# Will this change to a Trainium2 kernel pass its check?

The kernel runs 3 model parts in a row (nemotron, olmoe, olmo) on the 8 cores of one Trainium2 chip. It is written with Tile and Bass and kept as a source tree under src/, which a build step joins into one file. The check builds it, runs it in the instruction-level simulator with the race detector on, and compares the outputs with a reference. The source before the change passes.

## The change

~~~diff
--- a/src/common/order.py
+++ b/src/common/order.py
@@ -1,8 +1,5 @@
 from concourse import mybir
-NOSYNC = mybir.DependencyInfo(mybir.DependencyClass.NoSync, mybir.DependencyReason.DATA)
 SYNC = mybir.DependencyInfo(mybir.DependencyClass.Sync, mybir.DependencyReason.DATA)
 def wait_for(tc, inst, earlier, why):
     tc.add_manual_dep(inst, earlier.ins.name, SYNC, reason=why)
-def queue_behind(tc, inst, earlier, why):
-    tc.add_manual_dep(inst, earlier.name, NOSYNC, reason=why)
 
--- a/src/common/outputs.py
+++ b/src/common/outputs.py
@@ -1,7 +1,7 @@
 from src.common.evac import copy
 from src.common.kinds import N_CORES
-from src.common.order import queue_behind
 from src.common.transpose import transpose
+PACKET = 2048
 def natural(P, y, nat, bank):
     ps = P.bank(bank)
     rows, parts, tiles = ps.shape[0:3]
@@ -12,8 +12,6 @@
 def send(P, name, nat):
     dst = P.hbm[name][:, :].rearrange("(h p) (r e) -> p r h e", h=nat.shape[1], r=N_CORES)
     P.exchange.gather(dst, nat[:], "R p h e -> S p R h e")
-def store(P, name, index, engine, behind=None):
-    dma = engine.dma_start(out=P.outs[index][:, :], in_=P.hbm[name][:, :])
-    if behind is not None:
-        queue_behind(P.tc, dma.ins, behind, "the store fills the stream's rest")
+def store(P, name, index):
+    P.nc.scalar.dma_start(out=P.outs[index][:, :], in_=P.hbm[name][:, :], max_dma_last_dim=PACKET)
 
--- a/src/common/stream.py
+++ b/src/common/stream.py
@@ -32,12 +32,10 @@
     def run(self, until, after=None):
         done, count = {}, [0] * DEPTH
         with self.tc.tile_critical(name=f"loads_{until}", done=done):
-            section = self.tc.active_crit_inst
             if after is not None:
-                wait_for(self.tc, section, after, "the stream rests while the cores exchange")
+                wait_for(self.tc, self.tc.active_crit_inst, after, "the stream rests while the cores exchange")
             while not self.tiles or self.last != until:
                 self._issue(done, count)
-        return section
     @property
     def last(self):
         return self.loads[self.issued - 1].name
--- a/src/schedule.py
+++ b/src/schedule.py
@@ -116,7 +116,8 @@
     e_experts.step(P, 1)
     load("e_d3_1")
     e_experts.step(P, 2)
-    outputs.store(P, "y0", 0, P.nc.sync, behind=load("o_qkv3"))
+    outputs.store(P, "y0", 0)
+    load("o_qkv3")
     e_experts.step(P, 3)
     e_experts.finish(P)
     load("o_k1", after=sent())
@@ -137,7 +138,7 @@
     o_attention.weights(P)
     load("o_d3")
     outputs.send(P, "y1", tile("e_y1n"))
-    outputs.store(P, "y1", 1, P.nc.scalar)
+    outputs.store(P, "y1", 1)
     o_attention.mix(P)
     warm.spin(P, 16)
     enter("o_oproj")
~~~

## Review

The diff drops queue_behind, moves the y0 store from P.nc.sync to P.nc.scalar, and adds max_dma_last_dim=PACKET. Starting from those names: which lines of src/ still use queue_behind, NOSYNC or the section value, and which lines issue DMAs and on which engine?

~~~text
$ grep -rnE 'queue_behind|NOSYNC|dma_start|max_dma_last_dim|active_crit_inst|wait_for|outputs\.|P\.exchange|P\.outs|P\.hbm|PACKET' src
src/nemotron/down.py:23:        P.exchange.scatter(yr[:, i], sends[i][:], "R p S t -> S p R t")
src/nemotron/stats.py:15:    P.exchange.gather(every[:], mine[:], "R p k t -> S (R p) k t")
src/nemotron/intake.py:13:        nc.scalar.dma_start(out=gb[:, i, :], in_=P.ins[f"nemotron_{name}"].rearrange("(p j) -> p j", j=c.KT))
src/nemotron/intake.py:14:    nc.sync.dma_start(out=P.tile("n_xa")[:], in_=x[0 : c.TA, :])
src/nemotron/intake.py:15:    nc.sync.dma_start(out=P.tile("n_xb")[:], in_=x[c.TA : c.T, :])
src/nemotron/tables.py:13:                nc.scalar.dma_start(out=tab[:, i, half * h : (half + 1) * h], in_=P.ins[f"nemotron_{src}"][rows, :])
src/nemotron/tables.py:16:    nc.gpsimd.dma_start(out=P.tile("n_own_a")[:], in_=x[0 : c.TA, bass.ds(pid * c.OWN, c.OWN)])
src/nemotron/tables.py:17:    nc.gpsimd.dma_start(out=P.tile("n_own_b")[:], in_=x[c.TA : c.T, bass.ds(pid * c.OWN, c.OWN)])
src/nemotron/tables.py:19:    nc.scalar.dma_start(out=rows[0 : c.KT, :], in_=P.ins["nemotron_g_m"].rearrange("(j p) -> j p", p=128))
src/nemotron/tables.py:20:    nc.scalar.dma_start(out=rows[c.KT :, :], in_=P.ins["nemotron_b_m"].rearrange("(j p) -> j p", p=128))
src/nemotron/tables.py:22:    nc.gpsimd.dma_start(out=P.tile("n_rows_own")[:], in_=own[bass.ds(pid * c.OWN_T, c.OWN_T), :])
src/nemotron/close.py:16:    P.exchange.gather(x[:], y0[:, :, 0 : NEXT_TOKENS], "R p i t -> S p R i t")
src/nemotron/attention.py:73:        P.exchange.gather(P.tile("n_mix")[:, h], P.tile("n_mixs")[:, h, :], "R p t -> S p R t")
src/nemotron/oproj.py:23:                P.exchange.gather(dst[:, i, :, 0 : c.T], xs[:, i, :], "R p t -> S p R t")
src/schedule.py:44:        P.exchange = Exchange(tc)
src/schedule.py:46:        P.hbm = {f"y{i}": nc.dram_tensor(f"y{i}_all", list(outs[i].shape), BF16, addr_space="Shared") for i in range(2)}
src/schedule.py:57:    enter, load, tile, sent = P.arena.enter, P.stream.run, P.tile, P.exchange.sent
src/schedule.py:68:    P.exchange.open([tile("n_mix"), tile("n_xg"), tile("n_sts")], 3 + 3 + 1)
src/schedule.py:82:    P.exchange.open([tile("n_yr"), tile("e_x")], 3 + 1)
src/schedule.py:91:    enter, load, tile, sent = P.arena.enter, P.stream.run, P.tile, P.exchange.sent
src/schedule.py:94:    outputs.natural(P, tile("n_y0"), tile("n_y0n"), "n_nat")
src/schedule.py:96:    P.exchange.open([*map(tile, ("e_ssqs", "e_mix", "e_xm", "e_mss")), P.hbm["y0"]], 5)
src/schedule.py:109:    outputs.send(P, "y0", tile("n_y0n"))
src/schedule.py:115:    P.exchange.open([*map(tile, ("e_yr", "o_x", "o_ssqs", "o_mix", "o_yall")), P.hbm["y1"]], 6)
src/schedule.py:119:    outputs.store(P, "y0", 0, P.nc.sync, behind=load("o_qkv3"))
src/schedule.py:127:    enter, load, tile, sent = P.arena.enter, P.stream.run, P.tile, P.exchange.sent
src/schedule.py:132:    outputs.natural(P, tile("e_y1"), tile("e_y1n"), "e_nat")
src/schedule.py:139:    outputs.send(P, "y1", tile("e_y1n"))
src/schedule.py:140:    outputs.store(P, "y1", 1, P.nc.scalar)
src/schedule.py:147:    P.exchange.open([tile("o_yr"), tile("o_outg")], 2)
src/schedule.py:153:    P.exchange.close()
src/common/outputs.py:3:from src.common.order import queue_behind
src/common/outputs.py:13:    dst = P.hbm[name][:, :].rearrange("(h p) (r e) -> p r h e", h=nat.shape[1], r=N_CORES)
src/common/outputs.py:14:    P.exchange.gather(dst, nat[:], "R p h e -> S p R h e")
src/common/outputs.py:16:    dma = engine.dma_start(out=P.outs[index][:, :], in_=P.hbm[name][:, :])
src/common/outputs.py:18:        queue_behind(P.tc, dma.ins, behind, "the store fills the stream's rest")
src/common/stream.py:3:from src.common.order import wait_for
src/common/stream.py:9:PACKET = 1024
src/common/stream.py:15:    packet: int | None = PACKET
src/common/stream.py:35:            section = self.tc.active_crit_inst
(64 lines in all)
~~~

The grep printed src/schedule.py lines 44 to 153 as the place of the exchange opens and stores, and line 119 is the user of queue_behind through store. No other caller appeared in the printed 40 lines of 64. How are send, open and load ordered in schedule.py from 34 to 112?

~~~text
$ cat -n src/schedule.py | sed -n '34,112p'
34	IN_ORDER = {mybir.EngineType.PE, mybir.EngineType.Activation, mybir.EngineType.DVE}
35	STAGES = [*n_plan.STAGES, *e_plan.STAGES, *o_plan.STAGES]
36	def build(tc, ins, outs):
37	    nc = tc.nc
38	    sbuf, psum = open_pools(tc)
39	    with sbuf as sbuf_pool, psum as psum_pool:
40	        P = Program(tc, nc, ins, outs)
41	        bufs = [*consts.bufs(STAGES[0], STAGES[-1]), *n_plan.bufs(), *e_plan.bufs(), *o_plan.bufs()]
42	        banks = [*warm.banks(), *n_plan.banks(), *e_plan.banks(), *o_plan.banks()]
43	        P.arena = Arena(sbuf_pool, psum_pool, bufs, banks, STAGES, RING_BYTES)
44	        P.exchange = Exchange(tc)
45	        P.sems = Sems(P, "pipe")
46	        P.hbm = {f"y{i}": nc.dram_tensor(f"y{i}_all", list(outs[i].shape), BF16, addr_space="Shared") for i in range(2)}
47	        P.stream = Stream(tc, P.arena)
48	        P.stream.add(n_plan.loads(ins))
49	        P.stream.add(e_plan.loads(ins))
50	        P.stream.add(o_plan.loads(ins))
51	        with tc.manual_schedule(engines=IN_ORDER):
52	            nemotron(P)
53	            olmoe(P)
54	            olmo(P)
55	        P.arena.finish()
56	def nemotron(P):
57	    enter, load, tile, sent = P.arena.enter, P.stream.run, P.tile, P.exchange.sent
58	    P.rank = P.nc.vector.partition_id()
59	    n_intake.load(P)
60	    load("n_up2_1")
61	    P.consts = consts.Consts(P.nc, P.arena)
62	    n_tables.load(P)
63	    e_tables.load(P)
64	    o_tables.load(P)
65	    warm.spin(P, 14)
66	    n_intake.run(P)
67	    enter("n_attn")
68	    P.exchange.open([tile("n_mix"), tile("n_xg"), tile("n_sts")], 3 + 3 + 1)
69	    n_attention.run(P)
70	    enter("n_oproj")
71	    n_tables.own(P)
72	    load("n_dn0", after=n_oproj.run(P))
73	    n_stats.send(P)
74	    e_tables.run(P)
75	    o_tables.run(P)
76	    warm.spin(P, 8, "spin2")
77	    enter("n_up")
78	    load("e_qkv3", after=n_up.start(P))
79	    n_stats.spread(P)
80	    n_up.finish(P)
81	    enter("n_down")
82	    P.exchange.open([tile("n_yr"), tile("e_x")], 3 + 1)
83	    n_down.run(P)
84	    load("e_g0_1")
85	    load("e_u0_1", after=sent())
86	    enter("n_close")
87	    n_close.run(P)
88	    load("e_u1_1", after=sent())
89	    warm.spin(P, 14)
90	def olmoe(P):
91	    enter, load, tile, sent = P.arena.enter, P.stream.run, P.tile, P.exchange.sent
92	    enter("e_intake")
93	    e_intake.run(P)
94	    outputs.natural(P, tile("n_y0"), tile("n_y0n"), "n_nat")
95	    enter("e_qkv")
96	    P.exchange.open([*map(tile, ("e_ssqs", "e_mix", "e_xm", "e_mss")), P.hbm["y0"]], 5)
97	    e_qkv.run(P)
98	    load("e_d0_1", after=sent())
99	    warm.spin(P, 8)
100	    e_intake.own(P)
101	    enter("e_attn")
102	    e_attention.run(P)
103	    load("e_g2_0", after=sent())
104	    warm.spin(P, 14)
105	    enter("e_oproj")
106	    e_oproj.run(P)
107	    e_oproj.sums(P)
108	    load("e_u3_1", after=sent())
109	    outputs.send(P, "y0", tile("n_y0n"))
110	    warm.spin(P, 16)
111	    enter("e_experts")
112	    e_experts.first(P)
~~~

The first grep showed send going through P.exchange.gather and P.hbm tensors listed in P.exchange.open at schedule.py lines 96 and 115, cut at 40 of 64 lines. How does the rest of schedule.py, from 112 on, order the two stores, the loads and the next open?

~~~text
$ cat -n src/schedule.py | sed -n '112,160p'
112	    e_experts.first(P)
113	    e_oproj.norm(P)
114	    e_experts.start(P)
115	    P.exchange.open([*map(tile, ("e_yr", "o_x", "o_ssqs", "o_mix", "o_yall")), P.hbm["y1"]], 6)
116	    e_experts.step(P, 1)
117	    load("e_d3_1")
118	    e_experts.step(P, 2)
119	    outputs.store(P, "y0", 0, P.nc.sync, behind=load("o_qkv3"))
120	    e_experts.step(P, 3)
121	    e_experts.finish(P)
122	    load("o_k1", after=sent())
123	    enter("e_close")
124	    e_close.run(P)
125	    load("o_v0", after=sent())
126	def olmo(P):
127	    enter, load, tile, sent = P.arena.enter, P.stream.run, P.tile, P.exchange.sent
128	    enter("o_qkv")
129	    o_keys.clear_queries(P)
130	    o_qkv.project(P)
131	    load("o_g3", after=sent())
132	    outputs.natural(P, tile("e_y1"), tile("e_y1n"), "e_nat")
133	    o_keys.run(P, (0, 1, 2))
134	    o_qkv.finish(P)
135	    o_keys.run(P, (3, 4, 5))
136	    enter("o_attn")
137	    o_attention.weights(P)
138	    load("o_d3")
139	    outputs.send(P, "y1", tile("e_y1n"))
140	    outputs.store(P, "y1", 1, P.nc.scalar)
141	    o_attention.mix(P)
142	    warm.spin(P, 16)
143	    enter("o_oproj")
144	    o_oproj.run(P)
145	    o_oproj.norm(P)
146	    enter("o_up")
147	    P.exchange.open([tile("o_yr"), tile("o_outg")], 2)
148	    o_mlp.up(P)
149	    enter("o_down")
150	    o_mlp.down(P)
151	    enter("o_close")
152	    o_close.run(P)
153	    P.exchange.close()
~~~

The printed part of the grep over src/ holds no line of the exchange's own. Where is class Exchange defined, and where are its open, gather, sent and close methods?

~~~text
$ grep -rnE 'class Exchange|def (open|gather|scatter|sent|close)|class Stream|def _issue' src
src/common/arena.py:87:def open_pools(tc):
src/common/stream.py:25:class Stream:
src/common/stream.py:44:    def _issue(self, done, count):
src/common/exchange.py:5:class Exchange:
src/common/exchange.py:8:    def open(self, outs, pieces):
src/common/exchange.py:12:    def close(self):
src/common/exchange.py:20:    def sent(self):
src/common/exchange.py:22:    def gather(self, dst, src, pattern):
src/common/exchange.py:26:    def scatter(self, dst, src, pattern):
~~~

The class starts at line 5 of src/common/exchange.py, and open, close, sent and gather start at lines 8, 12, 20 and 22. In schedule.py the open at line 115 comes before the y0 store at 119, and 147 comes after the y1 store at 140, while the y1 send shares the open section of 115. What do open, close, sent and gather emit, and what makes a reader of P.hbm wait?

~~~text
$ cat -n src/common/exchange.py | sed -n '1,45p'
1	from src.common.kinds import N_CORES
2	GROUPS = [list(range(N_CORES))]
3	def whole(t):
4	    return t[tuple(slice(None) for _ in t.shape)]
5	class Exchange:
6	    def __init__(self, tc):
7	        self.tc, self.block, self.handle, self.used = tc, None, None, 0
8	    def open(self, outs, pieces):
9	        self.close()
10	        self.block = self.tc.collective(replica_groups=GROUPS, shared_outs=[whole(t) for t in outs], sems=pieces)
11	        self.handle, self.used, self.pieces = self.block.__enter__(), 0, pieces
12	    def close(self):
13	        if self.block:
14	            assert self.used == self.pieces, (self.used, self.pieces)
15	            self.block.__exit__(None, None, None)
16	            self.block = None
17	    def _slot(self):
18	        self.used += 1
19	        return self.handle.sems[self.used - 1]
20	    def sent(self):
21	        return self.handle.last_trigger
22	    def gather(self, dst, src, pattern):
23	        slot = self._slot()
24	        inc = self.handle.remote_dma_broadcast_einops(dst, src, remote_sem=slot, repeat=pattern)
25	        return self.handle.wait_inc(slot, inc, acquire=[dst])
26	    def scatter(self, dst, src, pattern):
27	        slot = self._slot()
28	        inc = self.handle.remote_dma_broadcast_einops(dst, src, remote_sem=slot, rearrange=pattern)
29	        return self.handle.wait_inc(slot, inc, acquire=[dst])
~~~

exchange.py lines 22 to 25 show that gather issues a broadcast and then wait_inc with acquire of the destination, so the order of y0 rests on wait_inc. Where in lib/ are wait_inc, last_trigger, collective and max_dma_last_dim defined, for whether the wait runs on an engine and the effect of the packet bound?

~~~text
$ grep -rnE 'def (wait_inc|last_trigger|collective|dma_start|remote_dma_broadcast_einops|manual_schedule)\b|max_dma_last_dim|class .*[Cc]ollective' lib/concourse
(library or docs, not printed)
~~~

The grep pointed to lib/concourse/tile.py lines 603 to 952 for the collective context, its wait at 727 and DMA calls. Hazards to weigh: y0 read before the pieces arrive, the Activation queue blocking on that wait, a semaphore reused at the close, and a packet bound rejected. Does the wait run on an engine, and what does acquire order?

~~~text
$ cat -n lib/concourse/tile.py | sed -n '705,784p'
(library or docs, not printed)
~~~

By the wait_inc text in tile.py (lines 727 to 782), on a collective's slot and without block_collective the marker itself executes nothing; for a buffer in acquire= that the peers wrote, reads and writes that this core makes afterwards wait until the pieces have arrived. The first grep placed stream.py's PACKET at 9. On which engine and with which semaphores do the loads go, which the store formerly followed, and what packet do they take?

~~~text
$ cat -n src/common/stream.py | sed -n '1,75p'
1	from dataclasses import dataclass
2	from src.common.kinds import BF16
3	from src.common.order import wait_for
4	SLOT_BYTES = 8192
5	N_SLOTS = 20
6	RING_BYTES = SLOT_BYTES * N_SLOTS
7	DEPTH = 4
8	DMA_INC = 16
9	PACKET = 1024
10	@dataclass
11	class Load:
12	    name: str
13	    free: tuple
14	    pieces: list
15	    packet: int | None = PACKET
16	def rows(name, src, run=None):
17	    n, cols = src.shape[1:]
18	    run = run or cols
19	    return Load(name, (cols // run, n, run), [(lambda t: t[:], src.rearrange("p n (g c) -> p g n c", c=run))], None)
20	def span(tile, row, first, cols):
21	    run = tile.shape[-1]
22	    if cols <= run:
23	        return tile[:, first // run, row, first % run : first % run + cols]
24	    return tile[:, first // run : (first + cols) // run, row, :]
25	class Stream:
26	    def __init__(self, tc, arena):
27	        self.tc, self.nc, self.arena = tc, tc.nc, arena
28	        self.loads, self.tiles, self.issued, self.freed = [], {}, 0, set()
29	        self.sems = [tc.alloc_semaphore(f"stream{i}") for i in range(DEPTH)]
30	    def add(self, loads):
31	        self.loads += loads
32	    def run(self, until, after=None):
33	        done, count = {}, [0] * DEPTH
34	        with self.tc.tile_critical(name=f"loads_{until}", done=done):
35	            section = self.tc.active_crit_inst
36	            if after is not None:
37	                wait_for(self.tc, section, after, "the stream rests while the cores exchange")
38	            while not self.tiles or self.last != until:
39	                self._issue(done, count)
40	        return section
41	    @property
42	    def last(self):
43	        return self.loads[self.issued - 1].name
44	    def _issue(self, done, count):
45	        i = self.issued
46	        assert i < N_SLOTS or self.loads[i - N_SLOTS].name in self.freed, f"{self.loads[i].name}: its slot is in use"
47	        load, sem = self.loads[i], self.sems[i % DEPTH]
48	        if count[i % DEPTH]:
49	            self.nc.sync.wait_ge(sem, count[i % DEPTH])
50	        tile = self.arena.raw(f"w_{load.name}", load.free, BF16, (i % N_SLOTS) * SLOT_BYTES)
51	        for view, src in load.pieces:
52	            self.nc.sync.dma_start(out=view(tile), in_=src, max_dma_last_dim=load.packet).then_inc(sem, DMA_INC)
53	            count[i % DEPTH] += DMA_INC
54	        done[(sem, count[i % DEPTH])] = [tile]
55	        self.tiles[load.name] = tile
56	        self.issued += 1
57	    def take(self, name):
58	        return self.tiles[name]
59	    def release(self, name):
60	        self.freed.add(name)
~~~

The grep in lib/ pointed to bass_primitives_rust.pyi line 410 and bass_core_rust.pyi line 749 for the packet bound, without its unit or limits. The old y1 store carried no bound. In docs/, what is said about max_dma_last_dim and its unit?

~~~text
$ grep -rnE 'max_dma_last_dim|MAX_DMA_LAST_DIM|last_dim' docs
(library or docs, not printed)
~~~

stream.py lines 48 to 56 put the loads on nc.sync with the stream's own semaphores, so a store on nc.scalar shares neither queue nor count with them. docs pointed to 05-dma-engines.md line 154. How does that page say a contiguous DRAM copy is split, and in what unit is the bound that the change sets to 2048?

~~~text
$ cat -n docs/trainium-docs/engines/05-dma-engines.md | sed -n '136,176p'
(library or docs, not printed)
~~~

The bound's unit was not shown. The earlier lib grep pointed to bass_core_rust.pyi line 749. What does that function do with max_dma_last_dim?

~~~text
$ cat -n lib/concourse/bass_core_rust.pyi | sed -n '730,785p'
(library or docs, not printed)
~~~

By the wait_inc text in tile.py, the ready signal of the next collective with the same token, here the open at schedule.py line 115, waits for the y0 count, while the store at line 119 is traced after that open. Does the lib say how a reader traced after that later open waits, and whether a rebase of the slot is ordered with it?

~~~text
$ grep -rnE 'REBASE|[Rr]ebase' lib/concourse/tile.py
(library or docs, not printed)
~~~

The pyi lines 744 to 753 give the packet bound as an integer argument of AP balancing with no unit, and tile.py's rebase lines 656 to 665 and 1250 to 1254 concern descriptor rings; neither shows how a reader traced after a later open waits. Those two points stay open.

## Verdict

1. The change moves the y0 store from nc.sync, behind load o_qkv3, to nc.scalar, drops the NoSync dependency, and bounds both stores' packets at 2048.
2. Read before arrival: send (schedule.py 109) goes through gather, whose wait_inc acquires P.hbm["y0"] (exchange.py 25). By the wait's description in tile.py, if the peers wrote a buffer and acquire= names it, accesses that this core makes to it afterwards, reads as well as writes, are held until the pieces have arrived. The old NoSync link guarded no data. Closed.
3. Stream: stream.py 49 to 54 keeps loads on nc.sync with their own semaphores; the section no longer needs to be returned to store. Closed.
4. Blocking, the weightiest risk: Activation is in IN_ORDER (line 34), so the store can hold step 3 until y0 arrives. The y0 send is traced at 109, ahead of the open at 115 and the store at 119, and the open's ready signal waits the arrivals out. No printed line makes a y0 send need work behind the store. This likely costs time at most; Pool's lowered order was not seen.
5. Reused slot: open at 115 precedes the store in both versions; its ready signal waits the y0 count first. The lowering of the late reader's wait was not read, so this is open but weighs little.
6. Packet: loads default to 1024 (stream.py 15), while those that rows builds pass None (stream.py 19); 2048 likely only resizes descriptors. Its unit stays open. Two PACKET names likely coexist, since schedule.py 35 uses several modules' STAGES.
7. Other users of queue_behind: the grep was cut at 40 of 64 lines, so this is open, weighed low.

Forecast: passes.

## The check

~~~text
tile_stack_nemotron_olmoe_olmo.py: 50 modules, 1852 lines
Relative error of output 0 in the simulator: 4.735e-03
Relative error of output 1 in the simulator: 5.458e-03
Relative error of output 2 in the simulator: 7.106e-03
1 passed
~~~

## What the pass rests on

The changed kernel passed with three small relative errors. The y0 order rests on acquire=[dst] at exchange.py line 25, whose text in tile.py began at 727 and was cut at 784. What does the body do with acquire and with acquire_for_writing, and does it refuse a wait that names the destination in the second alone?

~~~text
$ cat -n lib/concourse/tile.py | sed -n '783,850p'
(library or docs, not printed)
~~~

exchange.py line 10 hands P.hbm to the collective as a shared output. Where does tile.py treat shared_outs and refuse a shared output that no wait acquired, so that a patch dropping the acquire of y0 would be refused instead of racing?

~~~text
$ grep -rnE 'shared_outs|not acquired|never acquire|acquire_for_writing|unacquired' lib/concourse/tile.py
(library or docs, not printed)
~~~

The body at tile.py lines 797 to 805 passes both lists on and shows no refusal of a destination named in acquire_for_writing alone; tile.py line 629 names those two lists, and lines 742 to 744 describe the second for buffers that the peers read, or that this core's local_sem= sends read: of this core's accesses to them, only writes made afterwards are held. Does the y0 store at schedule.py 119 fail when the y0 arrivals are announced for later writes and not for reads?

The acquire of P.hbm["y0"] in gather, exchange.py line 25, makes the Activation store wait for the pieces from the other cores. The patch sends y0 as before, with the same slot and count, but announces the arrivals in acquire_for_writing, so later writes wait and the store's read does not. The open at schedule.py line 115 still makes the next ready signal wait on the count, likely without holding Activation. The store should then read y0_all while remote writes to it are unordered.

~~~diff
--- a/src/common/outputs.py
+++ b/src/common/outputs.py
@@ -11,7 +11,12 @@
     copy(P, nat[:], ps[:].rearrange("p h i e -> p h (i e)"), "act")
 def send(P, name, nat):
     dst = P.hbm[name][:, :].rearrange("(h p) (r e) -> p r h e", h=nat.shape[1], r=N_CORES)
-    P.exchange.gather(dst, nat[:], "R p h e -> S p R h e")
+    if name != "y0":
+        P.exchange.gather(dst, nat[:], "R p h e -> S p R h e")
+        return
+    slot = P.exchange._slot()
+    inc = P.exchange.handle.remote_dma_broadcast_einops(dst, nat[:], remote_sem=slot, repeat="R p h e -> S p R h e")
+    P.exchange.handle.wait_inc(slot, inc, acquire_for_writing=[dst])
 def store(P, name, index):
     P.nc.scalar.dma_start(out=P.outs[index][:, :], in_=P.hbm[name][:, :], max_dma_last_dim=PACKET)
 
~~~

The build likely succeeds and the run likely ends in a data race on y0_all between the remote writes and the Activation store's read, or in a read of unwritten bytes if the store runs early.

~~~text
tile_stack_nemotron_olmoe_olmo.py: 50 modules, 1857 lines
E   concourse.bass_interp.WorkerRaceCondition: Worker process crashed during simulation: 1 (exit code 1), 2 (exit code 1), 3 (exit code 1), 4 (exit code 1), 5 (exit code 1), 6 (exit code 1), 7 (exit code 1), 8 (exit code 1)
E   Worker 1 raised bass_rust.RaceCondition: Multi-core race on y0_all: prior op issued by core 0, current op issued by core 0 (detected on core 0)
E   READ(y0_all) without proper synchronization with prior op WRITE(y0_all) that updates collective_7_88 to 20, but this READ only waited on collective_7_88 >= 16. The current op is SDMA packets on HWDGE queue of Activation (qActDynamicHW) engines 0,1,2,3,4,5,6,7,8,9,10,11,12,13,14,15 (#12 on engine 0).
E   Prior Instruction I-1845 :  PL RemoteDMABroadcastHostgenTriggerAnt wait:S[DMAHOSTGEN2_88]>=64 out=[dt.bfloat16@y0_all_set:[[1, 1], [1, 589824]]] in=[dt.bfloat16@n_y0n_1584_set:[[768, 96], [1, 768]]] contiguous_bytes=768 remote_sem=115 remote_sem_name=collective_7_88 local_sem_update=SyncUpdate(sync_type='semaphore', id=138, ant_name='DMAHOSTGEN2_88', update_mode='sem-add-imm', update_value=16, update_reg=None) src_stride_d=0 src_stride_i=262144 src_stride_j=768 dst_stride_s=768 dst_stride_i=6144 dst_stride_j=589824 dim_i=96 dim_j=2 dst_shared=True cce=0 cce_dtype=0 replica_group_size=8 port_peer_only=False  layer=timed_kernel
E   Current Instruction I-2083 : ACT DMACopy wait:S[DMAHOSTGEN2_88]>=80 out=[dt.bfloat16@out_0_set:[[1024, 576], [1, 1024]]] in=[dt.bfloat16@y0_all_set:[[1024, 576], [1, 1024]]] queue=qActDynamicHW mode=Copy oob_is_err=True cce_op=AluOpType.bypass single_packet=False ant_dge_precooked=False  update:S[DMAHW6_88]+=16 layer=timed_kernel
E   Prior WRITE AP: PhysicalAccessPattern(ap=[[294912, 2], [3072, 96], [1, 384]], offset=0, dtype=dt.bfloat16, dynamic_ap_info=None, memref='y0_all', memsetref='y0_all_set', shape_register=None, bass_ap=None)
E   Current READ AP: PhysicalAccessPattern(ap=[[1024, 576], [1, 1024]], offset=0, dtype=dt.bfloat16, dynamic_ap_info=None, memref='y0_all', memsetref='y0_all_set', shape_register=None, bass_ap=None)
E   Shadow view of prior WRITE:1400
E   Shadow view of current READ:1612
E   Prior Instruction Traceback:
E     File "test_sim_stack_nemotron_olmoe_olmo.py", line 1161, in test_tile_stack_nemotron_olmoe_olmo
E       _rtest()
E     File "test_sim_stack_nemotron_olmoe_olmo.py", line 867, in test_tile_stack_nemotron_olmoe_olmo
E       _ret = tile_stack_nemotron_olmoe_olmo_kernel(tc, ins, outs)
E     File "src/main.py:19, in tile_stack_nemotron_olmoe_olmo_kernel
E       schedule__build(tc, ins, outs)
E     File "src/schedule.py:53, in schedule__build
E       schedule__olmoe(P)
E     File "src/schedule.py:109, in schedule__olmoe
E       common_outputs__send(P, "y0", tile("n_y0n"))
E     File "src/common/outputs.py:18, in common_outputs__send
E       inc = P.exchange.handle.remote_dma_broadcast_einops(dst, nat[:], remote_sem=slot, repeat="R p h e -> S p R h e")
E     File "concourse/tile.py", line 989, in remote_dma_broadcast_einops
E     File "concourse/bass.py", line 830, in remote_dma_broadcast_einops
E   Current Instruction Traceback:
E     File "test_sim_stack_nemotron_olmoe_olmo.py", line 1161, in test_tile_stack_nemotron_olmoe_olmo
E       _rtest()
E     File "test_sim_stack_nemotron_olmoe_olmo.py", line 867, in test_tile_stack_nemotron_olmoe_olmo
E       _ret = tile_stack_nemotron_olmoe_olmo_kernel(tc, ins, outs)
E     File "src/main.py:19, in tile_stack_nemotron_olmoe_olmo_kernel
E       schedule__build(tc, ins, outs)
E     File "src/schedule.py:53, in schedule__build
E       schedule__olmoe(P)
E     File "src/schedule.py:119, in schedule__olmoe
E       common_outputs__store(P, "y0", 0)
E     File "src/common/outputs.py:21, in common_outputs__store
E       P.nc.scalar.dma_start(out=P.outs[index][:, :], in_=P.hbm[name][:, :], max_dma_last_dim=common_outputs__PACKET)
E   caused by RuntimeError: in instruction I-2083: OpDebugInfo(OpDebugInfoData { op_name: None, tensorizer_id: None, filename: Some("tile_stack_nemotron_olmoe_olmo.py"), lineno: Some(361), bass_funcname: Some("common_outputs__store"), kernel_name: Some("test_tile_stack_nemotron_olmoe_olmo:timed_kernel"), 
E   (The other workers' errors are in this exception's `raised`, and on stderr.)
1 failed
~~~

## Why

The y0 store on nc.scalar passes with gather in src/common/exchange.py naming y0_all in acquire=. The broken run named y0_all in acquire_for_writing= instead and kept the send, the slot and the store. It ended in RaceCondition: the Activation queue's read of y0_all had waited on collective_7_88 only to 16, while a write by core 0's own broadcast updates it to 20. That bears out that the store's order rested on the acquire. The runs do not isolate the removed NoSync link, the 2048 bound or the move to nc.scalar; the changed kernel passed with all three together.

The y0 store held, on nc.sync before the change and on nc.scalar after it, where y0's arrivals were announced through acquire=, and raced on nc.scalar where they were announced through acquire_for_writing= alone.

Read before the verdict: src/schedule.py:34-112, src/schedule.py:112-160, src/common/exchange.py:1-45, lib/concourse/tile.py:705-784, src/common/stream.py:1-75, docs/trainium-docs/engines/05-dma-engines.md:136-176, lib/concourse/bass_core_rust.pyi:730-785.
